# Will this change to a Trainium2 kernel pass its check?

The kernel runs 3 model parts in a row (lintf, moonenc, read2) on the 8 cores of one Trainium2 chip. It is written with Tile and Bass and kept as a source tree under src/, which a build step joins into one file. The check builds it, runs it in the instruction-level simulator with the race detector on, and compares the outputs with a reference. The source before the change passes.

## The change

~~~diff
--- a/src/lintf/layer.py
+++ b/src/lintf/layer.py
@@ -41,7 +41,7 @@
     with exchange.open_(k, 2, t.part[1]) as cc:
         send_tiles(k, cc, t.part[1], t.yq)
 def total(k, t):
-    other.total(k, t)
+    return other.Total(k, t)
 def keep_rows(k, t):
     rows = k.nc.dram_tensor("y0_mine", [96, 1024], BF)
     for y0, cols in zip(t.y0, (slice(0, FIRST), slice(FIRST, WIDTH))):
--- a/src/lintf/rest.py
+++ b/src/lintf/rest.py
@@ -1,5 +1,5 @@
 from src.common.arena import PSUM
-from src.common.core import counts, touch, whole
+from src.common.core import counts
 from src.common.products import product
 from src.lintf import finish
 from src.lintf.config import FIRST, HALF, TILES
@@ -27,15 +27,18 @@
         done[(k.e3, self.count)] = [t.hidT, t.w_dn, *(t.yq[i] for i in sorted(tiles)), *(k.banks[b] for b in BANKS)]
         if self.x is not None:
             done[(k.e1, 1)] = [self.x, t.y0[0]]
-def total(k, t):
-    done = {}
-    with k.tc.tile_critical(name="lintf_rest", done=done):
-        touch(k.nc.vector, t.y0[1])
+class Total:
+    def __init__(self, k, t):
+        self.k, self.t = k, t
+    def fill(self):
         for h in range(2):
-            finish.total(k, t, 1, h, BANKS[h]).then_inc(k.mm, 1)
-            k.nc.vector.wait_ge(k.mm, h + 1)
-            finish.add(k, t, 1, h, BANKS[h]).then_inc(k.mm_d, 1)
-        counts(done, (k.mm, 2))
-        done[(k.mm_d, 2)] = [t.y0[1], t.part[1], t.res, k.const.ones, k.const.b_mdown, k.const.ident, *(k.banks[b] for b in BANKS)]
-        whole(done)
+            finish.total(self.k, self.t, 1, h, BANKS[h]).then_inc(self.k.e0, 1)
+    def after(self):
+        for h in range(2):
+            self.k.nc.vector.wait_ge(self.k.e0, h + 1)
+            finish.add(self.k, self.t, 1, h, BANKS[h]).then_inc(self.k.e1, 1)
+    def end(self, done):
+        k, t = self.k, self.t
+        counts(done, (k.e0, 2))
+        done[(k.e1, 2)] = [t.y0[1], t.part[1], t.res, k.const.ones, k.const.b_mdown, k.const.ident, *(k.banks[b] for b in BANKS)]
 
--- a/src/moonenc/layer.py
+++ b/src/moonenc/layer.py
@@ -10,11 +10,19 @@
         enter.run(k, t, l, rows, beside)
         gain = exchange.scatter(cc, 0, t.got[:HEAD], t.out[:], "R e S n t -> S e R n t")
         exchange.arrived(cc, 0, gain, t.got)
-def attend_and_share(k, t, l, idle):
+def attend_and_share(k, t, l, idle, between=None):
+    if between:
+        attend.run(k, t, l, idle)
+        between()
+        with exchange.open_(k, 1, t.mixA) as cc:
+            share(k, t, cc)
+        return
     with exchange.open_(k, 1, t.mixA) as cc:
         attend.run(k, t, l, idle)
-        gain = exchange.scatter(cc, 0, t.mixA[:], t.mixT[:], "R e S t -> S e R t")
-        exchange.arrived(cc, 0, gain, t.mixA)
+        share(k, t, cc)
+def share(k, t, cc):
+    gain = exchange.scatter(cc, 0, t.mixA[:], t.mixT[:], "R e S t -> S e R t")
+    exchange.arrived(cc, 0, gain, t.mixA)
 def finish(k, t, l, idle, beside=None):
     tail.run(k, t, l, idle, beside)
 def round_rows(k, t):
--- a/src/read2/gate.py
+++ b/src/read2/gate.py
@@ -1,21 +1,22 @@
 from src.common.arena import PSUM
-from src.common import constants, flips, warm
+from src.common import constants, flips
 from src.common.core import Act, Alu, counts, touch, whole
 from src.common.products import product
 from src.read2 import roots
 from src.read2.config import HID, KT, rows_of
 class Fold:
-    def __init__(self, k, t):
-        self.k, self.t = k, t
-    def fill(self):
-        warm.inline(self.k, PSUM["idle"], 13)
+    def __init__(self, k, t, other):
+        self.k, self.t, self.other = k, t, other
+        self.fill = other.fill
     def after(self):
         k, t, gain = self.k, self.t, constants.column(self.k, "read2_g_m")
+        self.other.after()
         for kk in range(KT):
             n, w = rows_of(kk), t.w_gu[:, kk].rearrange("p j n -> p (j n)")
             put = k.nc.vector.tensor_scalar(w[:n], w[:n], gain[:n, kk:kk + 1], None, op0=Alu.mult)
         put.then_inc(k.e3, 1)
     def end(self, done):
+        self.other.end(done)
         done[(self.k.e3, 1)] = [self.t.w_gu, self.k.const.cols]
 def hidden(k, t):
     nc, ps = k.nc, k.banks[PSUM["read.gate"]]
--- a/src/read2/layer.py
+++ b/src/read2/layer.py
@@ -1,8 +1,8 @@
 from src.common import exchange
 from src.common.core import BF
 from src.read2 import enter, gate, gather, merge, readout
-def fold(k, t):
-    return gate.Fold(k, t)
+def fold(k, t, other):
+    return gate.Fold(k, t, other)
 def clear(k, t):
     merge.clear(k, t)
 def enter_and_share(k, t, x):
--- a/src/schedule.py
+++ b/src/schedule.py
@@ -45,14 +45,11 @@
     n = weights.run("load_table0", n, moonenc_plan.qkvo_loads(mt, ins, 1) + dn1 + tables[:2], pace=4)
     moonenc.enter_and_share(k, mt, 1, mt.x)
     table.run(k, rt, 0)
-    moonenc.attend_and_share(k, mt, 1, 4)
+    moonenc.attend_and_share(k, mt, 1, 4, lambda: lintf.share_rest(k, lt))
     table.run(k, rt, 1)
-    n = weights.run("load_read", n, read2_plan.mlp_loads(rt, ins), pace=5)
-    moonenc.finish(k, mt, 1, 0, read2.fold(k, rt))
-    lintf.share_rest(k, lt)
-    n = weights.run("load_table5", n, tables[5:])
+    n = weights.run("load_read", n, read2_plan.mlp_loads(rt, ins) + tables[5:], pace=5)
+    moonenc.finish(k, mt, 1, 0, read2.fold(k, rt, lintf.total(k, lt)))
     read2.enter_and_share(k, rt, mt.x)
-    lintf.total(k, lt)
     y0 = lintf.keep_rows(k, lt)
     read2.clear(k, rt)
     moonenc.round_rows(k, mt)
~~~

## Review

Nothing has been printed yet beyond the change itself, which moves lintf.share_rest and lintf.total earlier. This call is to find out how src/lintf/rest.py uses its semaphores and banks before the change.

~~~text
$ cat -n src/lintf/rest.py | sed -n '1,50p'
1	from src.common.arena import PSUM
2	from src.common.core import counts, touch, whole
3	from src.common.products import product
4	from src.lintf import finish
5	from src.lintf.config import FIRST, HALF, TILES
6	BANKS = PSUM["lintf.rest"]
7	class Groups:
8	    def __init__(self, k, t, first, x=None):
9	        self.k, self.t, self.first, self.x, self.count = k, t, first, x, TILES
10	    def fill(self):
11	        k, t = self.k, self.t
12	        for m in range(self.count):
13	            i, h = divmod(self.first + m, 2)
14	            bank, cols = k.banks[BANKS[m % 2]][:, :HALF], slice(FIRST + HALF * h, FIRST + HALF * h + HALF)
15	            if m >= 2:
16	                k.nc.tensor.wait_ge(k.e3, m - 1)
17	            product(k, bank, [(t.hidT[:, kk, i, :], t.w_dn[:, kk, cols]) for kk in range(4)]).then_inc(k.e2, 1)
18	            k.nc.scalar.wait_ge(k.e2, m + 1)
19	            k.nc.scalar.copy(t.yq[i][:, HALF * h:HALF * h + HALF], bank).then_inc(k.e3, 1)
20	    def after(self):
21	        if self.x is not None:
22	            self.k.nc.scalar.copy(self.x[:], self.t.y0[0][:]).then_inc(self.k.e1, 1)
23	    def end(self, done):
24	        k, t = self.k, self.t
25	        counts(done, (k.e2, self.count))
26	        tiles = {(self.first + m) // 2 for m in range(self.count)}
27	        done[(k.e3, self.count)] = [t.hidT, t.w_dn, *(t.yq[i] for i in sorted(tiles)), *(k.banks[b] for b in BANKS)]
28	        if self.x is not None:
29	            done[(k.e1, 1)] = [self.x, t.y0[0]]
30	def total(k, t):
31	    done = {}
32	    with k.tc.tile_critical(name="lintf_rest", done=done):
33	        touch(k.nc.vector, t.y0[1])
34	        for h in range(2):
35	            finish.total(k, t, 1, h, BANKS[h]).then_inc(k.mm, 1)
36	            k.nc.vector.wait_ge(k.mm, h + 1)
37	            finish.add(k, t, 1, h, BANKS[h]).then_inc(k.mm_d, 1)
38	        counts(done, (k.mm, 2))
39	        done[(k.mm_d, 2)] = [t.y0[1], t.part[1], t.res, k.const.ones, k.const.b_mdown, k.const.ident, *(k.banks[b] for b in BANKS)]
40	        whole(done)
~~~

The old total at lines 30 to 40 of src/lintf/rest.py used mm and mm_d with its own touch on t.y0[1]; Groups uses e1, e2 and e3. This call is to find out where beside hooks are called and each place e0 to e3 are used.

~~~text
$ grep -rnE 'beside|k\.e[0-9]|\be[0-9]\b' src
src/common/core.py:13:    "e0", "e1", "e2", "e3",
src/common/exchange.py:40:    beside = view(room, other[0])
src/common/exchange.py:41:    arrived(cc, first + 1, gather(cc, first + 1, beside, other[0], "R p n -> S R p n"), room)
src/common/exchange.py:44:    store_rows(k, beside, other[1])
src/moonenc/norm.py:5:def run(k, t, x, gain, l, flipped, left_a, left_d, idle, beside=None):
src/moonenc/norm.py:11:    if beside:
src/moonenc/norm.py:12:        beside.fill()
src/moonenc/norm.py:26:    if beside:
src/moonenc/norm.py:27:        beside.after()
src/moonenc/tail.py:5:def run(k, t, l, idle, beside=None):
src/moonenc/tail.py:13:        mlp.run(k, t, l, beside)
src/moonenc/tail.py:20:        if beside:
src/moonenc/tail.py:21:            beside.end(done)
src/moonenc/layer.py:8:def enter_and_share(k, t, l, rows, beside=None):
src/moonenc/layer.py:10:        enter.run(k, t, l, rows, beside)
src/moonenc/layer.py:18:def finish(k, t, l, idle, beside=None):
src/moonenc/layer.py:19:    tail.run(k, t, l, idle, beside)
src/moonenc/weigh.py:9:    k.nc.tensor.wait_ge(k.e1, 2)
src/moonenc/weigh.py:19:    k.nc.tensor.wait_ge(k.e1, 1)
src/moonenc/mlp.py:19:def run(k, t, l, beside):
src/moonenc/mlp.py:21:    norm.run(k, t, t.x[:], "moonenc_g_m", l, 0, 0, 0, 13, beside)
src/moonenc/enter.py:52:def run(k, t, l, rows, beside=None):
src/moonenc/enter.py:58:        norm.run(k, t, rows[:, :WIDTH], "moonenc_g_a", l, 0, 0, 0, 12, beside)
src/moonenc/enter.py:80:        if beside:
src/moonenc/enter.py:81:            beside.end(done)
src/moonenc/scores.py:6:    k.nc.vector.tensor_copy(t.qB[:HEAD].rearrange("p (r t) -> p r t", r=8), t.got[:HEAD, :, 1, :]).then_inc(k.e0, 1)
src/moonenc/scores.py:9:        k.nc.gpsimd.tensor_copy(dst[:HEAD].rearrange("p (r t) -> p r t", r=8), t.got[:HEAD, :, n, :]).then_inc(k.e1, 1)
src/moonenc/scores.py:11:    k.nc.tensor.wait_ge(k.e0, 1)
src/moonenc/prepare.py:13:        nc.gpsimd.memset(t.hT[96:, 3, :], 1.0).then_inc(k.e0, 1)
src/moonenc/prepare.py:14:        nc.gpsimd.wait_ge(k.e0, 1)
src/moonenc/prepare.py:16:            nc.gpsimd.memset(t.got[rows, :, 0, :], 0.0).then_inc(k.e0, 1)
src/moonenc/prepare.py:19:        done[(k.e0, 3)] = [t.hT, t.got]
src/moonenc/prepare.py:24:        nc.gpsimd.memset(t.V[:, :, HEAD:HEAD + 1], 1.0).then_inc(k.e0, 1)
src/moonenc/prepare.py:25:        nc.gpsimd.wait_ge(k.e0, 1)
src/moonenc/prepare.py:27:            nc.gpsimd.memset(rows[32:64, :], 0.0).then_inc(k.e0, 1)
src/moonenc/prepare.py:28:            nc.gpsimd.wait_ge(k.e0, 2 if rows is t.qB else 4)
src/moonenc/prepare.py:29:            nc.gpsimd.memset(rows[64:, :], 0.0).then_inc(k.e0, 1)
src/moonenc/prepare.py:30:        nc.gpsimd.wait_ge(k.e0, 5)
src/moonenc/prepare.py:31:        nc.gpsimd.memset(t.kB[MAX_ROW:MAX_ROW + 1, :], 1.0).then_inc(k.e0, 1)
src/moonenc/prepare.py:32:        done[(k.e0, 6)] = [t.V, t.kB, t.qB]
(110 lines in all)
~~~

The PSUM names idle and read.gate appear in the change, and lintf.rest in line 6 of src/lintf/rest.py, without their bank numbers. This call is to find out in src/common/arena.py which banks lintf.rest has and which users share them.

~~~text
$ cat -n src/common/arena.py | sed -n '1,54p'
1	from concourse import mybir
2	BF, F32 = mybir.dt.bfloat16, mybir.dt.float32
3	SIZE = {BF: 2, F32: 4}
4	REGIONS = {
5	    "const": (0, 6400),
6	    "mail": (6400, 3392),
7	    "moon": (9792, 66560),
8	    "table": (76352, 55296),
9	    "flip": (131648, 55296),
10	    "live": (186944, 25888),
11	}
12	TOTAL = 212832
13	BANKS, PAIRED = 8, 4
14	PSUM = {
15	    "lintf.flip": (0, 1),
16	    "lintf.sums": (5, 6, 7, 5),
17	    "lintf.qkv": (2, 3), "lintf.heads": 5,
18	    "lintf.rows": 4,
19	    "lintf.scores": 6, "lintf.state": 7,
20	    "lintf.mix": (0, 1, 0),
21	    "lintf.project": (0, 1), "lintf.norm2": (2, 3),
22	    "lintf.up": (0, 1, 2, 3, 4, 5, 6, 7), "lintf.down": (0, 1, 2, 3),
23	    "lintf.finish": 0, "lintf.rest": (1, 6),
24	    "moon.angles": 5, "moon.norm": (7, 5), "moon.k_q": (0, 2), "moon.v": (4, 5), "moon.heads": (3, 6),
25	    "moon.scores": (0, 1),
26	    "moon.rows": 4, "moon.by_token": 7, "moon.weights": (5, 6),
27	    "moon.mix": (7, 0, 2),
28	    "moon.project": 0, "moon.up": (1, 2, 3), "moon.down": 4,
29	    "read.enter": 0, "read.gate": 0, "read.roots": (1, 5), "read.hid": 2, "read.down": (3, 4),
30	    "read.logits": (0, 1, 2, 3), "read.flip": (4, 5), "read.out": (6, 7), "read.merge": (0, 4),
31	    "table": (0, 1, 2, 3),
32	    "idle": 6,
33	}
34	class Arena:
35	    def __init__(self, nc):
36	        self.nc, self.base, self.placed = nc, -(-nc.sbuf_base // 32) * 32, {}
37	        self.slab = nc.sbuf_tensor("slab", [128, TOTAL // 4], F32)
38	        self.slab.__enter__()
39	    def close(self):
40	        self.slab.__exit__(None, None, None)
41	    def place(self, name, region, at, shape, dtype):
42	        first, size = REGIONS[region]
43	        need = SIZE[dtype]
44	        for n in shape[1:]:
45	            need *= n
46	        assert at % 32 == 0 and at + need <= size, f"{name}: {at} + {need} bytes in {region} ({size})"
47	        assert name not in self.placed, name
48	        self.placed[name] = self.nc.alloc_sbuf_tensor_at(name, list(shape), dtype, offset=self.base + first + at)
49	        return self.placed[name]
50	    def place_all(self, prefix, rows):
51	        out = type(prefix, (), {})()
52	        for name, region, at, shape, dtype in rows:
53	            setattr(out, name, self.place(f"{prefix}_{name}", region, at, shape, dtype))
54	        return out
~~~

src/moonenc/norm.py calls beside.fill at line 12 and beside.after at line 27. This call is to find out what stands between them on each engine.

~~~text
$ cat -n src/moonenc/norm.py | sed -n '1,30p'
1	from src.common.arena import PSUM
2	from src.common import constants, flips, norms, warm
3	from src.moonenc.config import EPS, KP, KT, OWN
4	BANKS = PSUM["moon.norm"]
5	def run(k, t, x, gain, l, flipped, left_a, left_d, idle, beside=None):
6	    nc = k.nc
7	    gains = constants.column(k, gain, 4 * l)
8	    norms.stats(k, 0, x, OWN, EPS)
9	    norms.shift(k, 0, OWN)
10	    norms.scale(k, 0, t.h[:], x, OWN, nc.vector)
11	    if beside:
12	        beside.fill()
13	    else:
14	        warm.inline(k, PSUM["idle"], idle)
15	    nc.tensor.wait_ge(k.scaled, 1)
16	    for g in range(2):
17	        nc.tensor.wait_ge((k.flip_a, k.flip_d)[g], (left_a, left_d)[g])
18	        blocks = [t.h[:, n::KT] for n in (2 * g, 2 * g + 1)]
19	        flips.flip(k, BANKS[g], blocks, OWN).then_inc(k.flip, 1)
20	        engine = (nc.scalar, nc.vector)[g]
21	        engine.wait_ge(k.flip, flipped + g + 1)
22	        for j in range(2):
23	            n = 2 * g + j
24	            put = flips.gain_out(engine, t.hT[:KP, n, :], k.half(BANKS[g])[:KP, j * OWN:(j + 1) * OWN], gains[:KP, n:n + 1])
25	        put.then_inc((k.flip_a, k.flip_d)[g], 1)
26	    if beside:
27	        beside.after()
28	def ready(k, left_a, left_d):
29	    k.nc.tensor.wait_ge(k.flip_a, left_a + 1)
30	    k.nc.tensor.wait_ge(k.flip_d, left_d + 1)
~~~

src/moonenc/tail.py calls beside.end at line 21 inside its block. This call is to find out how the tail block starts, what it touches and what it declares done.

~~~text
$ cat -n src/moonenc/tail.py | sed -n '1,22p'
1	from src.common import norms, warm
2	from src.common.core import counts, touch, whole
3	from src.moonenc import mlp, outproj
4	from src.moonenc.plan import weight
5	def run(k, t, l, idle, beside=None):
6	    done, c, b = {}, k.const, k.banks
7	    with k.tc.tile_critical(name=f"moon_tail{l}", done=done):
8	        touch(k.nc.vector, t.x, t.h, t.hT)
9	        touch(k.nc.scalar, t.hT, t.gT)
10	        touch(k.nc.gpsimd, k.norm.root)
11	        warm.inline(k, 4, idle)
12	        outproj.run(k, t, l)
13	        mlp.run(k, t, l, beside)
14	        more = norms.finish(k, done, 1)
15	        counts(done, (k.flip, 2), (k.flip_a, 1), (k.flip_d, 1), (k.mm, 5), (k.mm_a, 3))
16	        done[(k.mm, 1)] = [weight(t, "w_o", l)]
17	        done[(k.mm_d, 2)] = [
18	            t.x, t.h, t.hT, t.mixA, t.gT, *(weight(t, n, l) for n in ("w_up", "w_dn", "b_dn")), c.ident, c.late_f, c.ones, *b, *more,
19	        ]
20	        if beside:
21	            beside.end(done)
22	        whole(done)
~~~

src/moonenc/tail.py line 13 hands beside to mlp.run. This call is to find out which semaphores and banks the MLP uses after the hooks.

~~~text
$ cat -n src/moonenc/mlp.py | sed -n '1,36p'
1	from src.common.arena import PSUM
2	from src.common.core import Act, Alu
3	from src.common.products import product
4	from src.moonenc import norm
5	from src.moonenc.config import GROUPS, KP, KT, OWN, WIDTH
6	from src.moonenc.plan import weight
7	def up(k, t, l, g):
8	    w, (first, last) = weight(t, "w_up", l), GROUPS[g]
9	    for m in range(first, last):
10	        rows = [KP] * (KT - 1) + [KP + 1]
11	        steps = [(w[:rows[kk], kk, 128 * m:128 * m + 128], t.hT[:rows[kk], kk, :]) for kk in range(KT)]
12	        put = product(k, k.banks[PSUM["moon.up"][g]][:, OWN * (m - first):OWN * (m - first + 1)], steps)
13	    put.then_inc(k.mm, 1)
14	def gelu(k, t, g):
15	    first, last = GROUPS[g]
16	    k.nc.scalar.wait_ge(k.mm, 2 + g)
17	    k.nc.scalar.activation(t.gT[:, first:last, :].rearrange("p m t -> p (m t)"), k.banks[PSUM["moon.up"][g]][:, :OWN * (last - first)],
18	                           Act.Gelu_apprx_tanh).then_inc(k.mm_a, 1)
19	def run(k, t, l, beside):
20	    nc = k.nc
21	    norm.run(k, t, t.x[:], "moonenc_g_m", l, 0, 0, 0, 13, beside)
22	    norm.ready(k, 0, 0)
23	    nc.scalar.preload_act_table(Act.Gelu_apprx_tanh)
24	    for g in range(3):
25	        up(k, t, l, g)
26	        gelu(k, t, g)
27	    nc.scalar.preload_act_table(Act.Exp)
28	    out, w = k.banks[PSUM["moon.down"]][:OWN, :WIDTH], weight(t, "w_dn", l)
29	    nc.tensor.matmul(out, k.const.ones[:1, :OWN], weight(t, "b_dn", l)[:], start=True, stop=False)
30	    for g, (first, last) in enumerate(GROUPS):
31	        nc.tensor.wait_ge(k.mm_a, g + 1)
32	        for m in range(first, last):
33	            put = nc.tensor.matmul(out, t.gT[:, m, :], w[:, m, :], start=False, stop=m == 12)
34	    put.then_inc(k.mm, 1)
35	    nc.vector.wait_ge(k.mm, 5)
36	    nc.vector.tensor_tensor(t.x[:], out, t.x[:], op=Alu.add).then_inc(k.mm_d, 1)
~~~

The change calls finish.total and finish.add of src/lintf/finish.py inside the tail block. This call is to find out which engines, tiles and banks they read and write.

~~~text
$ cat -n src/lintf/finish.py | sed -n '1,27p'
1	from src.common.arena import PSUM
2	from src.common.core import Alu, counts, touch, whole
3	from src.common.products import product, row_of_ones
4	from src.lintf.config import FIRST, HALF, OWN
5	BANK = PSUM["lintf.finish"]
6	def columns(c, h):
7	    if c == 0:
8	        return slice(0, FIRST), slice(0, FIRST)
9	    return slice(FIRST + HALF * h, FIRST + HALF * h + HALF), slice(HALF * h, HALF * h + HALF)
10	def total(k, t, c, h, bank):
11	    cols, mine = columns(c, h)
12	    parts = [(k.const.ident[:OWN, :OWN], t.part[c][:, r, mine]) for r in range(8)]
13	    return product(k, k.banks[bank][:OWN, :mine.stop - mine.start], [row_of_ones(k, OWN, k.const.b_mdown[:, cols]), *parts])
14	def add(k, t, c, h, bank):
15	    cols, mine = columns(c, h)
16	    return k.nc.vector.tensor_tensor(t.y0[c][:, mine], k.banks[bank][:OWN, :mine.stop - mine.start], t.res[:, cols], op=Alu.add)
17	def first(k, t):
18	    done = {}
19	    with k.tc.tile_critical(name="lintf_finish", done=done):
20	        touch(k.nc.vector, t.y0[0])
21	        total(k, t, 0, 0, BANK).then_inc(k.mm, 1)
22	        k.nc.tensor.nop().then_inc(k.pace, 1)
23	        k.nc.vector.wait_ge(k.mm, 1)
24	        add(k, t, 0, 0, BANK).then_inc(k.mm_d, 1)
25	        counts(done, (k.mm, 1))
26	        done[(k.mm_d, 1)] = [t.y0[0], t.part[0], t.res, k.const.ones, k.const.b_mdown, k.const.ident, k.banks[BANK]]
27	        whole(done)
~~~

Open hazards: bank 1 (lintf.rest and moon.up), since after() follows the flip_d increment at norm.py line 25; e0 and e1 reuse. The flip and gain_out helpers stand between fill and after in norm.py. This call is to find out whether src/common/flips.py adds any wait of the tensor engine on the vector engine.

~~~text
$ cat -n src/common/flips.py | sed -n '1,17p'
1	from src.common.core import Act, Alu
2	def flip(k, bank, blocks, rows):
3	    out = k.half(bank)
4	    for n, block in enumerate(blocks):
5	        width = block.shape[-1]
6	        put = k.nc.tensor.transpose(out[:width, n * rows:(n + 1) * rows], block, k.const.ident[:rows, :rows])
7	    return put
8	def copy_out(engine, dst, src):
9	    return (engine.copy if hasattr(engine, "activation") else engine.tensor_copy)(dst, src)
10	def gain_out(engine, dst, src, gain, bias=None):
11	    if hasattr(engine, "activation"):
12	        if bias is None:
13	            return engine.mul(dst, src, gain)
14	        return engine.activation(dst, src, Act.Identity, bias=bias, scale=gain)
15	    if bias is None:
16	        return engine.tensor_scalar(dst, src, gain, None, op0=Alu.mult)
17	    return engine.tensor_scalar(dst, src, gain, bias, op0=Alu.mult, op1=Alu.add)
~~~

Bank 1 is the sharpest hazard: lintf.rest holds (1, 6), moon.up (1, 2, 3). This call is to find out how many columns GROUPS puts into bank 1.

~~~text
$ cat -n src/moonenc/config.py | sed -n '1,10p'
1	EPS = 1e-5
2	LAYERS = 2
3	OWN, WIDTH = 96, 416
4	KT, KP = 4, 104
5	HEADS, HEAD = 8, 52
6	TURN = 32
7	SCALE = 0.138675049
8	TOKENS, TILES, HALF = 768, 6, 384
9	MAX_ROW = 64
10	GROUPS = ((0, 5), (5, 10), (10, 13))
~~~

The total matmuls and the up matmuls both go through product. This call is to find out whether src/common/products.py adds a wait or a drain that could order the tensor engine after finish.add.

~~~text
$ cat -n src/common/products.py | sed -n '1,6p'
1	def product(k, out, steps, first=True, last=True):
2	    for n, (lhsT, rhs) in enumerate(steps):
3	        put = k.nc.tensor.matmul(out, lhsT, rhs, start=first and n == 0, stop=last and n == len(steps) - 1)
4	    return put
5	def row_of_ones(k, rows, bias):
6	    return k.const.ones[:1, :rows], bias
~~~

The earlier listing of e0 to e3 was cut at 40 lines. This call is to find out whether any other line of moonenc counts e0, e1, e2 or e3 inside the tail, including norm, mlp and outproj.

~~~text
$ grep -rnE 'k\.e[0-3]' src/moonenc
src/moonenc/weigh.py:9:    k.nc.tensor.wait_ge(k.e1, 2)
src/moonenc/weigh.py:19:    k.nc.tensor.wait_ge(k.e1, 1)
src/moonenc/scores.py:6:    k.nc.vector.tensor_copy(t.qB[:HEAD].rearrange("p (r t) -> p r t", r=8), t.got[:HEAD, :, 1, :]).then_inc(k.e0, 1)
src/moonenc/scores.py:9:        k.nc.gpsimd.tensor_copy(dst[:HEAD].rearrange("p (r t) -> p r t", r=8), t.got[:HEAD, :, n, :]).then_inc(k.e1, 1)
src/moonenc/scores.py:11:    k.nc.tensor.wait_ge(k.e0, 1)
src/moonenc/prepare.py:13:        nc.gpsimd.memset(t.hT[96:, 3, :], 1.0).then_inc(k.e0, 1)
src/moonenc/prepare.py:14:        nc.gpsimd.wait_ge(k.e0, 1)
src/moonenc/prepare.py:16:            nc.gpsimd.memset(t.got[rows, :, 0, :], 0.0).then_inc(k.e0, 1)
src/moonenc/prepare.py:19:        done[(k.e0, 3)] = [t.hT, t.got]
src/moonenc/prepare.py:24:        nc.gpsimd.memset(t.V[:, :, HEAD:HEAD + 1], 1.0).then_inc(k.e0, 1)
src/moonenc/prepare.py:25:        nc.gpsimd.wait_ge(k.e0, 1)
src/moonenc/prepare.py:27:            nc.gpsimd.memset(rows[32:64, :], 0.0).then_inc(k.e0, 1)
src/moonenc/prepare.py:28:            nc.gpsimd.wait_ge(k.e0, 2 if rows is t.qB else 4)
src/moonenc/prepare.py:29:            nc.gpsimd.memset(rows[64:, :], 0.0).then_inc(k.e0, 1)
src/moonenc/prepare.py:30:        nc.gpsimd.wait_ge(k.e0, 5)
src/moonenc/prepare.py:31:        nc.gpsimd.memset(t.kB[MAX_ROW:MAX_ROW + 1, :], 1.0).then_inc(k.e0, 1)
src/moonenc/prepare.py:32:        done[(k.e0, 6)] = [t.V, t.kB, t.qB]
src/moonenc/attend.py:45:    counts(done, (k.e0, 1), (k.e1, 2), (k.score, 6), (k.score_d, 6), (k.low, 6), (k.flip, 4), (k.flip_d, 6), (k.mm, weigh.COUNT), (k.exp, weigh.COUNT),
~~~

No line printed for src/moonenc beyond attend.py, scores.py, weigh.py and prepare.py counts e0 to e3. products.py adds no wait, so bank 1 stays unordered between finish.add and up. What does the check report for the changed kernel?

## Verdict

1. The change sends t.yq into t.part[1] after attend.run of layer 1 and runs lintf.total inside moon_tail1: matmuls at norm.py line 12, additions at line 27.
2. Before, total was its own section.
3. Bank 1 fires. arena.py lines 23 and 28 give it to both lintf.rest and moon.up. The vector engine raises flip_d at norm.py line 25, then waits for e0 and reads bank 1 from column 0 in finish.add. The tensor engine waits for flip_a and flip_d (norm.py lines 29 and 30), then up(0) writes columns 0 to 479 (5 x 96). Neither flips.py nor products.py makes it wait for e1. Groups was safe because its scalar copies precede the flip_a increment.
4. e0 and e1: the printed moonenc lines show no other use in the tail: closed.
5. The bank 1 data race weighs most.

Forecast: data race.

## The check

~~~text
tile_stack_lintf_moonenc_read2.py: 48 modules, 2028 lines
E   concourse.bass_interp.WorkerRaceCondition: Worker process crashed during simulation: 1 (exit code 1), 2 (exit code 1), 3 (exit code 1), 4 (exit code 1), 5 (exit code 1), 6 (exit code 1), 7 (exit code 1), 8 (exit code 1)
E   Worker 1 raised bass_rust.PsumBankConflict: PSUM bank conflict (core 0): DVE READ(pair0) and the earlier PE WRITE(pair0) both use PSUM bank 1, partitions 0-31, and nothing orders them: the earlier instruction is PE instruction #1165 and engine DVE is only synchronized with PE instructions through #1159. Two engines may not access one 2048-byte PSUM bank within the same 32-partition quadrant at the same time, reads included and whether or not their bytes overlap (here partitions 0-127 on PE and 0-95 on DVE): the bank is one single-ported RAM per partition and the hardware does not arbitrate. On trn2 the NEFF runs to completion and NRT reports TRAINIUM_NC_ERROR_TYPE_PSUM_COLLISION (NRT_EXEC_COMPLETED_WITH_ERR, code 1004), a colliding read can return corrupted data and a colliding Activation or DVE write is mostly dropped; measured for every pairing of a PE write, an Activation read or write and a DVE read or write in one block, clean across quadrants and across banks. Order the two with a semaphore wait, or put them on different banks. (neuron-cc's scheduler fences such pairs, in a
E   Prior Instruction I-2861 :  PE Matmult out=[dt.float32@pair0_set+608:[[1024, 128], [1, 96]]] in=[dt.bfloat16@timed_kernel/moon_hT_201_set+96:[[384, 104], [1, 96]], dt.bfloat16@timed_kernel/moon_w_up1_183_set+1792:[[6656, 104], [1, 128]]] start_tensor_calc=False stop_tensor_calc=False tile_size=(128, 128) tile_position=(0, 0)  layer=timed_kernel
E   Current Instruction I-2845 : DVE TensorTensor wait:S[mm]>=30 out=[dt.bfloat16@timed_kernel/lintf_y0_1_171_set:[[608, 96], [1, 304]]] in=[dt.float32@pair0_set+512:[[1024, 96], [1, 304]], dt.float32@timed_kernel/lintf_res_164_set+416:[[1024, 96], [1, 304]]] op=AluOpType.add  update:S[e1]++1 layer=timed_kernel
E   Prior WRITE AP: PhysicalAccessPattern(ap=[[1024, 128], [1, 96]], offset=608, dtype=dt.float32, dynamic_ap_info=None, memref='pair0', memsetref='pair0_set', shape_register=None, bass_ap=None)
E   Current READ AP: PhysicalAccessPattern(ap=[[1024, 96], [1, 304]], offset=512, dtype=dt.float32, dynamic_ap_info=None, memref='pair0', memsetref='pair0_set', shape_register=None, bass_ap=None)
E   Prior Instruction Traceback:
E     File "test_sim_stack_lintf_moonenc_read2.py", line 1161, in test_tile_stack_lintf_moonenc_read2
E       _rtest()
E     File "test_sim_stack_lintf_moonenc_read2.py", line 867, in test_tile_stack_lintf_moonenc_read2
E       _ret = tile_stack_lintf_moonenc_read2_kernel(tc, ins, outs)
E     File "src/main.py:13, in tile_stack_lintf_moonenc_read2_kernel
E       schedule__run(tc, ins, outs)
E     File "src/schedule.py:15, in schedule__run
E       schedule__program(k, lt, mt, rt, ins, outs)
E     File "src/schedule.py:51, in schedule__program
E       moonenc_layer__finish(k, mt, 1, 0, read2_layer__fold(k, rt, lintf_layer__total(k, lt)))
E     File "src/moonenc/layer.py:27, in moonenc_layer__finish
E       moonenc_tail__run(k, t, l, idle, beside)
E     File "src/moonenc/tail.py:13, in moonenc_tail__run
E       moonenc_mlp__run(k, t, l, beside)
E     File "src/moonenc/mlp.py:25, in moonenc_mlp__run
E       moonenc_mlp__up(k, t, l, g)
E     File "src/moonenc/mlp.py:12, in moonenc_mlp__up
E       put = common_products__product(k, k.banks[common_arena__PSUM["moon.up"][g]][:, moonenc_config__OWN * (m - first):moonenc_config__OWN * (m - first + 1)], steps)
E     File "src/common/products.py:3, in common_products__product
E       put = k.nc.tensor.matmul(out, lhsT, rhs, start=first and n == 0, stop=last and n == len(steps) - 1)
E   Current Instruction Traceback:
E     File "test_sim_stack_lintf_moonenc_read2.py", line 1161, in test_tile_stack_lintf_moonenc_read2
E       _rtest()
E     File "test_sim_stack_lintf_moonenc_read2.py", line 867, in test_tile_stack_lintf_moonenc_read2
E       _ret = tile_stack_lintf_moonenc_read2_kernel(tc, ins, outs)
E     File "src/main.py:13, in tile_stack_lintf_moonenc_read2_kernel
E       schedule__run(tc, ins, outs)
E     File "src/schedule.py:15, in schedule__run
E       schedule__program(k, lt, mt, rt, ins, outs)
E     File "src/schedule.py:51, in schedule__program
E       moonenc_layer__finish(k, mt, 1, 0, read2_layer__fold(k, rt, lintf_layer__total(k, lt)))
E     File "src/moonenc/layer.py:27, in moonenc_layer__finish
E       moonenc_tail__run(k, t, l, idle, beside)
...
E       lintf_finish__add(self.k, self.t, 1, h, lintf_rest__BANKS[h]).then_inc(self.k.e1, 1)
E     File "src/lintf/finish.py:16, in lintf_finish__add
E       return k.nc.vector.tensor_tensor(t.y0[c][:, mine], k.banks[bank][:lintf_config__OWN, :mine.stop - mine.start], t.res[:, cols], op=common_core__Alu.add)
E   (The other workers' errors are in this exception's `raised`, and on stderr.)
1 failed
~~~

## Finding the cause

Worker 1 names a PsumBankConflict on bank 1: finish.add read of pair0 columns from 512 against the PE up matmul. This call is to find out whether the other workers in check.log raised the same error or a second one.

~~~text
$ grep -rnE 'Worker [0-9]+ raised|PsumBankConflict|RaceCondition|Deadlock|uninitialized' check.log
605:E   concourse.bass_interp.WorkerRaceCondition: Worker process crashed during simulation: 1 (exit code 1), 2 (exit code 1), 3 (exit code 1), 4 (exit code 1), 5 (exit code 1), 6 (exit code 1), 7 (exit code 1), 8 (exit code 1)
606:E   Worker 1 raised bass_rust.PsumBankConflict: PSUM bank conflict (core 0): DVE READ(pair0) and the earlier PE WRITE(pair0) both use PSUM bank 1, partitions 0-31, and nothing orders them: the earlier instruction is PE instruction #1165 and engine DVE is only synchronized with PE instructions through #1159. Two eng
~~~

The banks between fill and after must be known in the changed source. This call is to find out how Total in src/lintf/rest.py now reads and where a tensor wait can be placed.

~~~text
$ cat -n src/lintf/rest.py | sed -n '20,44p'
20	    def after(self):
21	        if self.x is not None:
22	            self.k.nc.scalar.copy(self.x[:], self.t.y0[0][:]).then_inc(self.k.e1, 1)
23	    def end(self, done):
24	        k, t = self.k, self.t
25	        counts(done, (k.e2, self.count))
26	        tiles = {(self.first + m) // 2 for m in range(self.count)}
27	        done[(k.e3, self.count)] = [t.hidT, t.w_dn, *(t.yq[i] for i in sorted(tiles)), *(k.banks[b] for b in BANKS)]
28	        if self.x is not None:
29	            done[(k.e1, 1)] = [self.x, t.y0[0]]
30	class Total:
31	    def __init__(self, k, t):
32	        self.k, self.t = k, t
33	    def fill(self):
34	        for h in range(2):
35	            finish.total(self.k, self.t, 1, h, BANKS[h]).then_inc(self.k.e0, 1)
36	    def after(self):
37	        for h in range(2):
38	            self.k.nc.vector.wait_ge(self.k.e0, h + 1)
39	            finish.add(self.k, self.t, 1, h, BANKS[h]).then_inc(self.k.e1, 1)
40	    def end(self, done):
41	        k, t = self.k, self.t
42	        counts(done, (k.e0, 2))
43	        done[(k.e1, 2)] = [t.y0[1], t.part[1], t.res, k.const.ones, k.const.b_mdown, k.const.ident, *(k.banks[b] for b in BANKS)]
~~~

Bank 6 of lintf.rest is named idle too, and warm.inline runs in tail.py line 11 on bank 4. This call is to find out what warm.inline does with a bank and a count.

~~~text
$ grep -rnE . src/common/warm.py
1:def inline(k, bank, count, blocks=4):
2:    ident = k.const.ident
3:    wide = ident[:].rearrange("p (o n) -> p o n", o=1).to_broadcast([128, blocks, 128])
4:    for _ in range(count):
5:        k.nc.tensor.matmul(k.banks[bank][:, :128 * blocks].rearrange("p (o n) -> p o n", o=blocks), ident[:], wide, start=True, stop=True)
~~~

The printed lines of check.log give one error text, the bank 1 conflict of Worker 1 (core 0); the errors of the other crashed workers are not among them. Total in src/lintf/rest.py has no tensor wait on e1 after finish.add, and warm.inline takes bank 4 in tail.py. Does a tensor wait for e1 at 1 clear the conflict?

The check names a DVE read of pair0 from column 512 (bank 1), which is finish.add for h = 0 (src/lintf/finish.py line 16), against the PE write of up at src/moonenc/mlp.py line 12. arena.py gives bank 1 to lintf.rest and moon.up. In after() the vector engine reads bank 1 only after raising flip_d (norm.py line 25), while the last waits of the tensor engine before up(0) writes the same bank are those for flip_a and flip_d (norm.py lines 29 and 30). Handing Total to read2.fold at line 51 of src/schedule.py placed the addition inside the tail and set it off. Bank 6 has no later use in the tail on the lines read, so a wait for the first e1 increment suffices.

~~~diff
--- a/src/lintf/rest.py
+++ b/src/lintf/rest.py
@@ -37,6 +37,7 @@
         for h in range(2):
             self.k.nc.vector.wait_ge(self.k.e0, h + 1)
             finish.add(self.k, self.t, 1, h, BANKS[h]).then_inc(self.k.e1, 1)
+        self.k.nc.tensor.wait_ge(self.k.e1, 1)
     def end(self, done):
         k, t = self.k, self.t
         counts(done, (k.e0, 2))
~~~

The kernel likely passes: the tensor engine holds up(0) until the first finish.add has read bank 1, the vector engine needs nothing later from the tensor engine to get there, and the second addition on bank 6 meets no later writer in the tail.

~~~text
tile_stack_lintf_moonenc_read2.py: 48 modules, 2029 lines
Relative error of output 0 in the simulator: 2.978e-03
Relative error of output 1 in the simulator: 3.474e-03
Relative error of output 2 in the simulator: 1.018e-02
1 passed
~~~

## Why

In src/lintf/rest.py, Total.after has the vector engine read bank 1 in finish.add after raising flip_d at src/moonenc/norm.py line 25. The tensor engine waits for flip_a and flip_d in norm.ready, then up(0) in src/moonenc/mlp.py writes bank 1, which src/common/arena.py gives to both lintf.rest and moon.up. Nothing ordered that read and that write, and Worker 1 raised PsumBankConflict on bank 1. Adding one tensor wait for e1 at 1 in Total.after made the check pass, which bears out the missing order.

In these runs, the bank 1 read of finish.add failed inside the tail while up(0) waited for flip_a and flip_d but not for e1; it held there once the tensor engine also waited for that read's own increment, and before the change in a section of its own.

Read before the verdict: src/lintf/rest.py:1-50, src/common/arena.py:1-54, src/moonenc/norm.py:1-30, src/moonenc/tail.py:1-22, src/moonenc/mlp.py:1-36, src/lintf/finish.py:1-27, src/common/flips.py:1-17, src/moonenc/config.py:1-10, src/common/products.py:1-6.
